# Will this change to a Trainium2 kernel pass its check?

The kernel runs 3 model parts in a row (gte, moonl, ernie) on the 8 cores of one Trainium2 chip. It is written with Tile and Bass and kept as a source tree under src/, which a build step joins into one file. The check builds it, runs it in the instruction-level simulator with the race detector on, and compares the outputs with a reference. The source before the change passes.

## The change

~~~diff
--- a/src/ernie/mlp.py
+++ b/src/ernie/mlp.py
@@ -14,6 +14,8 @@
             for t in range(8):
                 last = pe.matmul(out[:, f], w[:, t, f * 128 : f * 128 + 128], e.h2A[:, t, :], start=t == 0, stop=t == 7)
         last.then_inc(s.ep, 1)
+def pe_down(k):
+    pe, e, s = k.nc.tensor, k.e, k.s
     pe.wait_ge(s.eh, 2)
     y = k.bank.f32(7, 192).rearrange("p (t n) -> p t n", t=8)
     for m in range(8):
@@ -24,6 +26,8 @@
     act, e, s = k.nc.scalar, k.e, k.s
     act.wait_ge(s.ep, GATE)
     act.activation(e.eact[:], k.bank.f32(4, 72), ACT.Silu).then_inc(s.eh, 1)
+def act_part(k):
+    act, e, s = k.nc.scalar, k.e, k.s
     act.wait_ge(s.ep, DOWN)
     act.copy(e.epart[:], k.bank.f32(7, 192)).then_inc(s.ed, 1)
 def dve(k):
--- a/src/moonl/first.py
+++ b/src/moonl/first.py
@@ -70,7 +70,7 @@
         k.fill(1)
     last.then_inc(s.fd, 1)
     keys.pe(k, keys.REST)
-    k.fill(20)
+    k.fill(26)
     side.pe_rows(k)
 def act(k):
     act, m, s = k.nc.scalar, k.m, k.s
--- a/src/schedule.py
+++ b/src/schedule.py
@@ -83,8 +83,8 @@
     m_first.pool(k)
     e_oproj.pool(k)
     m_mlp.pool(k, (0, 1, 2))
+    m_rows.pool(k)
     e_mlp.pool(k)
-    m_rows.pool(k)
     m_rows.pool_done(k)
     for sem, sends in ((s.s_mpart, 3), (s.s_f2, 4), (s.sent, 17)):
         nc.gpsimd.wait_ge(sem, sends * SENT)
@@ -120,6 +120,7 @@
     e_oproj.pe(k)
     e_mlp.pe(k)
     m_rows.pe(k)
+    e_mlp.pe_down(k)
     e_mlp.finish_pe(k)
 def act(k):
     consts.act_loads(k)
@@ -146,6 +147,7 @@
     m_mlp.act_parts(k, (0, 1, 2))
     e_mlp.act(k)
     m_rows.act(k)
+    e_mlp.act_part(k)
     e_mlp.finish_act(k)
 def dve(k):
     k.pid_dve = k.nc.vector.partition_id()
@@ -175,11 +177,11 @@
     e_oproj.dve_rows(k)
     m_mlp.dve_own(k)
     e_oproj.dve_all(k)
-    e_mlp.dve(k)
     m_mlp.dve_sum(k)
     m_mlp.dve_last(k)
+    e_mlp.dve(k)
+    m_rows.dve(k)
     e_mlp.dve_part(k)
-    m_rows.dve(k)
     m_rows.dve_land(k)
     e_mlp.finish_dve(k)
 def run(tc, ins, outs):
~~~

## Review

The change splits e_mlp.pe and e_mlp.act in two and reorders m_rows against e_mlp on four engines. The first question is what order Pool and most of PE have in src/schedule.py before the change.

~~~text
$ cat -n src/schedule.py | sed -n '40,119p'
40	    items += [gate(s.s_lat, 4 * SENT), gate(s.up, 4)] + keys[3:] + [gate(s.mz, 1)] + down_w + e_loads.key_value_w(k)
41	    items += [gate(s.vp, 4)] + values[:3] + [gate(s.s_mmix, SENT)] + e_keys.gates(gate, s, 8) + queries[:2]
42	    items += [gate(s.s_h2, 3 * SENT)] + e_keys.gates(gate, s, 16) + queries[2:]
43	    last = [gate(s.s_f2, 4 * SENT)] + values[3:] + e_loads.out_w(k)
44	    return items, last + e_loads.gate_w(k) + e_keys.gates(gate, s, len(e_keys.GROUPS)) + e_loads.up_w(k) + e_loads.down_w(k)
45	def sp(k):
46	    nc, s = k.nc, k.s
47	    first = g_loads.inputs(k) + g_loads.out_w(k) + g_loads.gate_w(k) + g_loads.up_w(k) + g_loads.down_w(k)
48	    sizes = []
49	    stream.issue(k, first, sizes, bound=None)
50	    k.pid = nc.sync.partition_id()
51	    rest, last = loads(k)
52	    k.at = stream.places(first + rest + last)
53	    stream.issue(k, rest, sizes)
54	    stream.issue(k, last, sizes, stream.CALM)
55	    nc.sync.wait_ge(s.rw, 3)
56	    nc.sync.wait_ge(s.l0, 2 * FIRST_GOT)
57	    nc.sync.nop().then_inc(s.done0, 1)
58	def pool(k):
59	    nc, s = k.nc, k.s
60	    consts.pool(k)
61	    g_qkv.pool_fill(k)
62	    g_turn.pool(k)
63	    g_qkv.pool(k, k.g.wkh, k.g.wk, "wk")
64	    g_qkv.pool(k, k.g.wqh, k.g.wq, "wq")
65	    exchange.hello(k)
66	    consts.pool_loads(k)
67	    attention.pool(k, k.ga)
68	    g_attn.pool(k)
69	    g_oproj.pool(k)
70	    m_reorder.pool(k)
71	    m_first.pool_clear(k)
72	    g_mlp.pool(k)
73	    m_inp.pool(k)
74	    m_proj.pool(k)
75	    m_lift.pool(k)
76	    g_rows.pool(k)
77	    g_side.pool_parts(k)
78	    attention.pool(k, k.ma)
79	    e_mlp.clear(k)
80	    g_side.pool_sum(k)
81	    m_attn.pool(k)
82	    m_oproj.pool(k)
83	    m_first.pool(k)
84	    e_oproj.pool(k)
85	    m_mlp.pool(k, (0, 1, 2))
86	    e_mlp.pool(k)
87	    m_rows.pool(k)
88	    m_rows.pool_done(k)
89	    for sem, sends in ((s.s_mpart, 3), (s.s_f2, 4), (s.sent, 17)):
90	        nc.gpsimd.wait_ge(sem, sends * SENT)
91	def pe(k):
92	    k.pid_pe = k.nc.tensor.partition_id()
93	    k.nc.tensor.wait_ge(k.s.ones, 1)
94	    warm.keep(k, 6, 7)
95	    g_turn.pe(k, (0, 1, 2))
96	    g_turn.pe_biases(k)
97	    g_turn.pe_tables(k)
98	    g_qkv.pe(k, 0)
99	    g_turn.pe(k, (3, 4))
100	    g_qkv.pe(k, 1)
101	    g_qkv.pe(k, 2)
102	    g_qkv.pe_values(k)
103	    g_attn.pe(k, k.ga)
104	    g_turn.pe_own(k)
105	    params.pe(k)
106	    g_oproj.pe(k)
107	    g_mlp.pe(k)
108	    m_inp.pe(k)
109	    m_proj.pe(k)
110	    g_rows.pe(k)
111	    g_side.pe_down(k)
112	    e_keys.pe(k, e_keys.EARLY)
113	    m_lift.pe(k)
114	    m_attn.pe(k, k.ma)
115	    m_oproj.pe(k)
116	    k.fill.give(m_mlp.steps(k))
117	    m_first.pe(k)
118	    e_qkv.pe(k)
119	    e_attn.pe(k)
~~~

Lines 83 to 90 and 92 to 119 show the Pool order (m_mlp.pool, e_mlp.pool, m_rows.pool) and most of PE. The lines did not yet show Activation and DVE. What stands on those two engines up to the end of src/schedule.py?

~~~text
$ cat -n src/schedule.py | sed -n '119,198p'
119	    e_attn.pe(k)
120	    e_oproj.pe(k)
121	    e_mlp.pe(k)
122	    m_rows.pe(k)
123	    e_mlp.finish_pe(k)
124	def act(k):
125	    consts.act_loads(k)
126	    k.nc.scalar.preload_act_table_set("natural_log_exp_and_others")
127	    g_turn.act(k)
128	    g_qkv.act(k)
129	    attention.act(k, k.ga)
130	    g_turn.act_own(k)
131	    g_oproj.act(k)
132	    g_mlp.act(k)
133	    m_inp.act(k)
134	    m_proj.act(k)
135	    g_side.act_parts(k)
136	    e_keys.act(k, e_keys.EARLY)
137	    m_lift.act(k)
138	    attention.act(k, k.ma)
139	    m_oproj.act(k)
140	    m_first.act(k)
141	    e_qkv.act(k)
142	    m_mlp.act_up(k, (0,))
143	    e_attn.act(k)
144	    m_mlp.act_up(k, (1, 2))
145	    e_oproj.act(k)
146	    m_mlp.act_parts(k, (0, 1, 2))
147	    e_mlp.act(k)
148	    m_rows.act(k)
149	    e_mlp.finish_act(k)
150	def dve(k):
151	    k.pid_dve = k.nc.vector.partition_id()
152	    g_turn.dve(k)
153	    g_qkv.dve(k)
154	    attention.dve(k, k.ga)
155	    params.dve(k)
156	    g_oproj.dve(k)
157	    g_mlp.dve(k)
158	    m_inp.dve(k)
159	    g_side.dve_hidden(k)
160	    m_proj.dve(k)
161	    g_rows.dve(k)
162	    e_keys.dve(k, e_keys.EARLY)
163	    m_lift.dve(k)
164	    attention.dve(k, k.ma)
165	    m_oproj.dve(k)
166	    m_first.dve(k)
167	    e_qkv.dve(k)
168	    g_side.dve_rows(k)
169	    m_mlp.dve_up(k, (0,))
170	    e_qkv.dve_turn(k)
171	    e_attn.dve(k)
172	    e_attn.dve_mix(k)
173	    m_mlp.dve_up(k, (1, 2))
174	    e_oproj.dve(k)
175	    e_oproj.dve_rows(k)
176	    m_mlp.dve_own(k)
177	    e_oproj.dve_all(k)
178	    e_mlp.dve(k)
179	    m_mlp.dve_sum(k)
180	    m_mlp.dve_last(k)
181	    e_mlp.dve_part(k)
182	    m_rows.dve(k)
183	    m_rows.dve_land(k)
184	    e_mlp.finish_dve(k)
185	def run(tc, ins, outs):
186	    nc = tc.nc
187	    k = SimpleNamespace(tc=tc, nc=nc, ins=ins, outs=outs, s=sems.make(tc), bank=arena.Banks(nc), tables=consts.tables(nc), fill=fill.Fill())
188	    k.c, k.g, k.m, k.e = (arena.place(nc, p) for p in (consts.PLAN, g_plan.PLAN, m_plan.PLAN, e_plan.PLAN))
189	    s = k.s
190	    k.ga, k.ma = g_attn.describe(k), m_attn.describe(k)
191	    placed = [t[:] for part in (k.c, k.g, k.m, k.e) for t in vars(part).values()] + [k.bank.all[:]]
192	    rows = {s.done0: k.g.land0[:], s.done1: k.m.land1[:]}
193	    done = {(sem, 1): [t] for sem, t in rows.items()} | {(s.done2, 2): [t for t in placed if all(t.tensor.name != r.tensor.name for r in rows.values())]}
194	    with tc.tile_critical(name="layers", done=done):
195	        for program in (sp, pool, pe, act, dve):
196	            program(k)
197	    out = outs[0][:, :].rearrange("(j r) d -> j r d", r=8)
198	    out1 = outs[1][:, :].rearrange("(i r) d -> i r d", r=8)
~~~

Lines 147 to 148 show Activation running e_mlp.act then m_rows.act, and lines 178 to 184 show DVE running e_mlp.dve, m_mlp.dve_sum, dve_last, e_mlp.dve_part, m_rows.dve. What does each stage of src/ernie/mlp.py read, write, wait for and increment?

~~~text
$ cat -n src/ernie/mlp.py | sed -n '1,80p'
1	from src.common import exchange, warm
2	from src.common.exchange import FIRST_GOT
3	from src.common.isa import ACT, ALU
4	from src.common.stream import landed
5	from src.ernie.config import DOWN, FT, GATE, TOTAL, UP
6	def pe(k):
7	    pe, e, s = k.nc.tensor, k.e, k.s
8	    for name in ("ewg", "ewu", "ewd"):
9	        landed(k, pe, name)
10	    pe.wait_ge(s.er3, 2)
11	    for w, bank in ((e.ewg, 4), (e.ewu, 5)):
12	        out = k.bank.f32(bank, 72).rearrange("p (f n) -> p f n", f=FT)
13	        for f in range(FT):
14	            for t in range(8):
15	                last = pe.matmul(out[:, f], w[:, t, f * 128 : f * 128 + 128], e.h2A[:, t, :], start=t == 0, stop=t == 7)
16	        last.then_inc(s.ep, 1)
17	    pe.wait_ge(s.eh, 2)
18	    y = k.bank.f32(7, 192).rearrange("p (t n) -> p t n", t=8)
19	    for m in range(8):
20	        for f in range(FT):
21	            last = pe.matmul(y[:, m, :], e.ewd[:, f, m * 128 : m * 128 + 128], e.ehid[:, f, :], start=f == 0, stop=f == FT - 1)
22	    last.then_inc(s.ep, 1)
23	def act(k):
24	    act, e, s = k.nc.scalar, k.e, k.s
25	    act.wait_ge(s.ep, GATE)
26	    act.activation(e.eact[:], k.bank.f32(4, 72), ACT.Silu).then_inc(s.eh, 1)
27	    act.wait_ge(s.ep, DOWN)
28	    act.copy(e.epart[:], k.bank.f32(7, 192)).then_inc(s.ed, 1)
29	def dve(k):
30	    dve, e, s = k.nc.vector, k.e, k.s
31	    dve.wait_ge(s.ep, UP)
32	    dve.wait_ge(s.eh, 1)
33	    dve.tensor_tensor(e.ehid[:].rearrange("p f n -> p (f n)"), e.eact[:], k.bank.f32(5, 72), op=ALU.mult).then_inc(s.eh, 1)
34	def dve_part(k):
35	    dve, e, s = k.nc.vector, k.e, k.s
36	    dve.wait_ge(s.ed, 1)
37	    dve.tensor_copy(e.parts[:, 0, :], e.epart[:]).then_inc(s.ef, 1)
38	def clear(k):
39	    k.nc.gpsimd.wait_ge(k.s.ko, 2)
40	    k.nc.gpsimd.wait_ge(k.s.qo_d, 1)
41	    k.nc.gpsimd.wait_ge(k.s.qo_a, 1)
42	    k.nc.gpsimd.memset(k.e.x2A[:, 1:8, :], 0.0).then_inc(k.s.ones, 1)
43	    k.nc.gpsimd.memset(k.e.parts[:, 1:8, :], 0.0).then_inc(k.s.ones, 1)
44	    k.nc.gpsimd.wait_ge(k.s.ones, 7)
45	    k.nc.gpsimd.wait_ge(k.s.mz, 2)
46	def pool(k):
47	    e, s = k.e, k.s
48	    k.nc.gpsimd.wait_ge(s.ed, 1)
49	    exchange.to_first(k, [e.parts[:, r, :] for r in range(8)], e.epart[:], s.xf)
50	def finish_pe(k):
51	    pe, e, s = k.nc.tensor, k.e, k.s
52	    warm.keep(k, 6, 0)
53	    pe.wait_ge(s.ef, 2)
54	    pe.wait_ge(s.xf, FIRST_GOT)
55	    for r in range(8):
56	        last = pe.matmul(k.bank.f32(6, 192), k.c.id[:], e.parts[:, r, :], start=r == 0, stop=r == 7)
57	    last.then_inc(s.ep, 1)
58	    pe.wait_ge(s.ey, 1)
59	    for half in range(2):
60	        for t in range(4):
61	            last = pe.transpose(k.bank.bf(4 + half, 512, rows=(0, 24))[:, t * 128 : t * 128 + 128], e.yT[:, 4 * half + t, :], k.c.id[:])
62	        last.then_inc(s.rwp, 1)
63	def finish_dve(k):
64	    dve, e, s = k.nc.vector, k.e, k.s
65	    dve.wait_ge(s.x2A, FIRST_GOT)
66	    dve.wait_ge(s.ep, TOTAL)
67	    out = e.yT[:].rearrange("p t (i r) -> p t i r", i=3)
68	    dve.tensor_tensor(out, k.bank.f32(6, 192).rearrange("p (t i r) -> p t i r", t=8, r=8), e.x2A[:].rearrange("p r (t i) -> p t i r", t=8), op=ALU.add).then_inc(s.ey, 1)
69	    dve.wait_ge(s.rwp, 5)
70	    dve.tensor_copy(e.erows[:, 0:512], k.bank.bf(4, 512, rows=(0, 24))).then_inc(s.done2, 1)
71	def finish_act(k):
72	    act, e, s = k.nc.scalar, k.e, k.s
73	    act.wait_ge(s.rwp, 6)
74	    act.copy(e.erows[:, 512:1024], k.bank.bf(5, 512, rows=(0, 24))).then_inc(s.done2, 1)
~~~

The stage m_rows moves against e_mlp on four engines, so its own reads, writes and semaphores matter as well. Which module of src/ is imported under the name m_rows, and under which names are the other stages imported?

~~~text
$ grep -rnE import src/schedule.py
1:from types import SimpleNamespace
2:from src.common import arena, attention, consts, params, sems, stream
3:from src.common import exchange, fill, warm
4:from src.common.exchange import FIRST_GOT, SENT
5:from src.ernie import attn as e_attn
6:from src.ernie import keys as e_keys
7:from src.ernie import loads as e_loads
8:from src.ernie import mlp as e_mlp
9:from src.ernie import oproj as e_oproj
10:from src.ernie import plan as e_plan
11:from src.ernie import qkv as e_qkv
12:from src.gte import attn as g_attn
13:from src.gte import loads as g_loads
14:from src.gte import mlp as g_mlp
15:from src.gte import oproj as g_oproj
16:from src.gte import plan as g_plan
17:from src.gte import qkv as g_qkv
18:from src.gte import rows as g_rows
19:from src.gte import side as g_side
20:from src.gte import turn as g_turn
21:from src.moonl import attn as m_attn
22:from src.moonl import first as m_first
23:from src.moonl import inp as m_inp
24:from src.moonl import lift as m_lift
25:from src.moonl import loads as m_loads
26:from src.moonl import mlp as m_mlp
27:from src.moonl import oproj as m_oproj
28:from src.moonl import plan as m_plan
29:from src.moonl import proj as m_proj
30:from src.moonl import reorder as m_reorder
31:from src.moonl import rows as m_rows
~~~

src/ernie/mlp.py lines 17 to 22 put the down product in bank 7 after eh reaches 2, line 28 reads it on Activation and increments ed, for which line 36 waits on DVE, and line 31 of src/schedule.py imports m_rows from src.moonl.rows. Which banks, tiles and semaphores does src/moonl/rows.py use on each engine?

~~~text
$ cat -n src/moonl/rows.py | sed -n '1,80p'
1	from src.common import exchange
2	from src.common.exchange import FIRST_GOT
3	from src.moonl.mlp import P0
4	def landing(k, r):
5	    return k.m.land1[64 * (r // 4) : 64 * (r // 4) + 64, r % 4, :]
6	def half(k, x):
7	    return k.bank.bf(2 + x, 512, rows=(0, 64))
8	def pe(k):
9	    pe, m, s = k.nc.tensor, k.m, k.s
10	    pe.wait_ge(s.pt, P0 + 3)
11	    pe.wait_ge(s.y1, 1)
12	    for x in range(2):
13	        for t in range(4):
14	            last = pe.transpose(half(k, x)[:, t * 128 : t * 128 + 128], m.y1T[:, 4 * x + t, :], k.c.id[:])
15	        last.then_inc(s.rwp, 1)
16	def act(k):
17	    k.nc.scalar.wait_ge(k.s.rwp, 4)
18	    k.nc.scalar.copy(k.m.mrows[:, 512:1024], half(k, 1)).then_inc(k.s.rwa, 1)
19	def dve(k):
20	    k.nc.vector.wait_ge(k.s.rwp, 3)
21	    k.nc.vector.tensor_copy(k.m.mrows[:, 0:512], half(k, 0)).then_inc(k.s.rw, 1)
22	def dve_land(k):
23	    dve, m, s = k.nc.vector, k.m, k.s
24	    dve.wait_ge(s.rw, 4)
25	    dve.wait_ge(s.rwa, 1)
26	    dve.tensor_copy(landing(k, 0), m.mrows[:]).then_inc(s.rw, 1)
27	def pool(k):
28	    k.nc.gpsimd.wait_ge(k.s.rw, 4)
29	    k.nc.gpsimd.wait_ge(k.s.rwa, 1)
30	    exchange.to_first(k, [landing(k, r) for r in range(8)], k.m.mrows[:], k.s.l1)
31	def pool_done(k):
32	    pool, s = k.nc.gpsimd, k.s
33	    pool.wait_ge(s.rw, 5)
34	    pool.wait_ge(s.l1, FIRST_GOT)
35	    pool.sem_inc(s.done1, 1)
~~~

src/moonl/rows.py uses banks 2 and 3 (line 7), rwp 3 and 4, rw 4 and 5, rwa, l1, and line 10 waits for pt and line 11 for y1. The hazards are a cycle through eh, y1 and rwp, the fill of 26 steps, and bank reuse. What do the DVE and PE stages of src/moonl/mlp.py wait for?

~~~text
$ cat -n src/moonl/mlp.py | sed -n '1,80p'
1	from src.common import exchange, mlp, norms
2	from src.common.exchange import GOT
3	from src.common.isa import ALU
4	from src.moonl.config import CFG
5	G0, D0, P0, U0 = 4, 5, 4, 6
6	def steps(k):
7	    pe, m, s = k.nc.tensor, k.m, k.s
8	    pe.wait_ge(s.no, norms.H2)
9	    pe.wait_ge(s.xx2, 3 * GOT)
10	    for g in range(len(CFG.GROUPS)):
11	        yield from mlp.up_steps(k, CFG, m.h2[:], m.mwg, m.mwu, g, G0)
12	    yield from mlp.down_steps(k, CFG, m.mhid, m.mwd, G0)
13	def act_up(k, groups, back=True):
14	    k.nc.scalar.preload_act_table(CFG.FUNC)
15	    for g in groups:
16	        mlp.up_act(k, CFG, k.m.mact, g, G0)
17	    if back:
18	        k.nc.scalar.preload_act_table_set(norms.TABLES)
19	def act_parts(k, runs):
20	    for j in runs:
21	        mlp.part_act(k, CFG, k.m.mpart, j, D0)
22	def dve_up(k, groups):
23	    for g in groups:
24	        mlp.up_dve(k, CFG, k.m.mact, k.m.mhid, g, G0)
25	def dve_own(k):
26	    mlp.own_dve(k, CFG, k.m.x2[:].rearrange("p t n -> p (t n)"), k.m.mu[:], D0)
27	def dve_sum(k):
28	    m, s = k.m, k.s
29	    mlp.sum_dve(k, CFG, m.mu[:], m.mrecv, m.mu[:], (s.xp2_1, s.xp2_2, s.xp2_3), U0 + 1)
30	def dve_last(k):
31	    dve, m, s = k.nc.vector, k.m, k.s
32	    x = CFG.ORDER[2]
33	    dve.wait_ge(s.su, U0 + 3)
34	    dve.wait_ge((s.xp2_1, s.xp2_2, s.xp2_3)[x - 1], GOT)
35	    dve.tensor_tensor(m.y1T[:].rearrange("p t n -> p (t n)"), m.mu[:], m.mrecv[:, x - 1], op=ALU.add).then_inc(s.y1, 1)
36	def pool(k, runs):
37	    m, s = k.m, k.s
38	    for j in runs:
39	        x = CFG.ORDER[j]
40	        k.nc.gpsimd.wait_ge(s.pt, P0 + j + 1)
41	        exchange.to_die(k, [(x, m.mrecv[:, x - 1], m.mpart[:, x - 1], (s.xp2_1, s.xp2_2, s.xp2_3)[x - 1])], s.s_mpart)
~~~

The change raises k.fill(20) to k.fill(26) in src/moonl/first.py. What does that file's PE stage do around this line, and which fills stand before it?

~~~text
$ cat -n src/moonl/first.py | sed -n '30,109p'
30	    act, m, s = k.nc.scalar, k.m, k.s
31	    act.wait_ge(s.fx, 2)
32	    rms_act(k, 2, 1, own(k), columns(m.fsq[:]), m.frs[:], k.bank.f32(6, FIRST), 8, k.c.eps[:, 1:2])
33	def pe_squares(k):
34	    rms_pe(k, 2, 1, columns(k.m.fsq[:]), k.bank.f32(6, FIRST), range(8))
35	def dve_norm(k):
36	    dve, m, s = k.nc.vector, k.m, k.s
37	    dve.wait_ge(s.fx, 2)
38	    dve.tensor_tensor(columns(m.fxg[:]), own(k), cast(col(k, "moonl_g_m"), FIRST), op=ALU.mult).then_inc(s.ng, 1)
39	    dve.wait_ge(s.ng, 4)
40	    dve.wait_ge(s.nr, 4)
41	    dve.tensor_tensor(normed(k)[:, OWN], columns(m.fxg[:]), spread(m.frs[:], 1, 8), op=ALU.mult).then_inc(s.fh, 1)
42	def pool_send(k):
43	    m, s = k.m, k.s
44	    k.nc.gpsimd.wait_ge(s.fh, 1)
45	    exchange.to_die(k, [(x, m.hF[:, SLOT.index(x)], m.hF[:, OWN], s.xf1) for x in range(1, 4)], s.sent)
46	def pool_clear(k):
47	    k.nc.gpsimd.wait_ge(k.s.op, 1)
48	    k.nc.gpsimd.memset(k.m.mwd[:, 5], 0.0).then_inc(k.s.mz, 1)
49	    k.nc.gpsimd.memset(k.m.land1[:].bitcast(F32), 0.0).then_inc(k.s.mz, 1)
50	def pe(k):
51	    pe, m, s = k.nc.tensor, k.m, k.s
52	    for name in ("mwg", "mwu", "mwd"):
53	        landed(k, pe, name)
54	    pe.wait_ge(s.fh, 1)
55	    pe.wait_ge(s.xf1, 3 * GOT)
56	    for w, b in ((m.mwg, 4), (m.mwu, 5)):
57	        if b == 5:
58	            keys.copied(k, pe, keys.LAST[-1])
59	        out = k.bank.f32(b, len(HIDDEN) * COLS).rearrange("p (f b n) -> p f b n", f=len(HIDDEN), b=len(SLOT))
60	        for f, first in enumerate(HIDDEN):
61	            for t in range(8):
62	                last = pe.matmul(out[:, f], w[:, t, first : first + 128], normed(k)[:, :, t, :], start=t == 0, stop=t == 7)
63	        last.then_inc(s.fg, 1)
64	    side.pe_squares(k)
65	    pe.wait_ge(s.fa, 2)
66	    out = k.bank.f32(6, 8 * COLS).rearrange("p (m c) -> p m c", m=8)
67	    for f in range(len(HIDDEN)):
68	        for i in range(8):
69	            last = pe.matmul(out[:, i], m.mwd[:, f, i * 128 : i * 128 + 128], m.fhid[:, f, :], start=f == 0 and i == 0, stop=f == len(HIDDEN) - 1 and i == 7)
70	        k.fill(1)
71	    last.then_inc(s.fd, 1)
72	    keys.pe(k, keys.REST)
73	    k.fill(20)
74	    side.pe_rows(k)
75	def act(k):
76	    act, m, s = k.nc.scalar, k.m, k.s
77	    keys.act(k, keys.LAST)
78	    act.preload_act_table(CFG.FUNC)
79	    side.act_squares(k)
80	    act.wait_ge(s.fg, 1)
81	    act.activation(m.fact[:], k.bank.f32(4, len(HIDDEN) * COLS), CFG.FUNC).then_inc(s.fa, 1)
82	    act.preload_act_table_set(TABLES)
83	    side.act_rstd(k)
84	    keys.act(k, keys.REST)
85	def dve(k):
86	    dve, m, s = k.nc.vector, k.m, k.s
87	    dve.wait_ge(s.fg, 2)
88	    dve.wait_ge(s.fa, 1)
89	    dve.tensor_tensor(m.fhid[:].rearrange("p f c -> p (f c)"), m.fact[:], k.bank.f32(5, len(HIDDEN) * COLS), op=ALU.mult).then_inc(s.fa, 1)
90	    dve.wait_ge(s.fd, 1)
91	    dve.tensor_copy(m.fpart[:].rearrange("p b (m n) -> p b m n", m=8), down(k)).then_inc(s.fp, 1)
92	    for j, x in enumerate((0, 1)):
93	        b = SLOT.index(x)
94	        dve.tensor_tensor(columns(m.fu[:, j]), columns(residual(k)[:, b]), down(k)[:, b], op=ALU.add).then_inc(s.fs, 1)
95	    flat = lambda ap: ap.rearrange("p j n -> p (j n)")
96	    side.dve_out(k)
97	    for x in range(1, 4):
98	        dve.wait_ge(s.fs, x + 1)
99	        dve.wait_ge((s.xp3_1, s.xp3_2, s.xp3_3)[x - 1], 2 * GOT if x == 3 else GOT)
100	        out = k.e.x6[:].rearrange("p j t n -> p (j t n)") if x == 3 else flat(m.fu[:])
101	        dve.tensor_tensor(out, flat(m.fu[:]), flat(m.frecv[:, x - 1]), op=ALU.add).then_inc(s.y3 if x == 3 else s.fs, 1)
102	def pool(k):
103	    m, s = k.m, k.s
104	    k.nc.gpsimd.wait_ge(s.fp, 1)
105	    two, three = SLOT.index(2), SLOT.index(3)
106	    exchange.to_die(k, [(1, m.frecv[:, 0], m.fpart[:, 0:2], s.xp3_1), (2, m.frecv[:, 1], m.fpart[:, two : three + 1], s.xp3_2),
107	                        (3, m.frecv[:, 2, 0], m.fpart[:, three], s.xp3_3), (3, m.frecv[:, 2, 1], m.fpart[:, two], s.xp3_3)], s.s_f2)
108	    side.pool_rows(k)
~~~

Line 187 of src/schedule.py builds fill.Fill and line 116 gives it m_mlp.steps. How does src/common/fill.py take steps from that generator, and what happens when a call asks for more steps than remain?

~~~text
$ cat -n src/common/fill.py | sed -n '1,60p'
1	def run(steps):
2	    for _ in steps:
3	        pass
4	def some(steps, n):
5	    for _ in range(n):
6	        next(steps)
7	class Fill:
8	    def __init__(self):
9	        self.give(iter(()))
10	    def give(self, steps):
11	        self.steps, self.taken = steps, 0
12	    def __call__(self, n):
13	        for _ in range(n):
14	            self.taken += next(self.steps, self) is not self
15	    def beat(self, i, every):
16	        self(i % every == every - 1)
17	    def to(self, n):
18	        self(n - self.taken)
19	    def rest(self):
20	        run(self.steps)
~~~

src/common/fill.py lines 12 to 14 take n steps from the generator, with a default past its end. The fill of 26 therefore emits six further steps of m_mlp.steps ahead of side.pe_rows. What does each step of up_steps and down_steps in src/common/mlp.py hold, wait for and write?

~~~text
$ cat -n src/common/mlp.py | sed -n '1,80p'
1	from src.common.isa import ALU
2	SLOTS = 4
3	def bank(k, cfg, b, j):
4	    n = SLOTS * cfg.TOK
5	    return k.bank.f32(b, n, at=j * n)
6	def whole(k, cfg, b, g):
7	    return k.bank.f32(b, len(cfg.GROUPS[g]) * SLOTS * cfg.TOK)
8	def out(k, cfg, slot):
9	    return k.bank.f32(cfg.DOWN + slot, cfg.KT * cfg.TOK)
10	def up_steps(k, cfg, xp, wg, wu, g, g0):
11	    pe, s = k.nc.tensor, k.s
12	    if g >= 2:
13	        pe.wait_ge(s.hd, g0 + g - 1)
14	    for w, b, sem in ((wg, g % 2, s.gt), (wu, 2 + g % 2, s.up)):
15	        for j, f in enumerate(cfg.GROUPS[g]):
16	            first = cfg.TILES[f]
17	            dst = bank(k, cfg, b, j).rearrange("p (s n) -> p s n", s=SLOTS)
18	            for t in range(cfg.KT):
19	                last = pe.matmul(dst, w[:, t, first : first + 128], xp[:, :, t, :], start=t == 0, stop=t == cfg.KT - 1)
20	                if t == cfg.KT - 1 and f == cfg.GROUPS[g][-1]:
21	                    last.then_inc(sem, 1)
22	                yield
23	def up_act(k, cfg, buf, g, g0):
24	    act, s = k.nc.scalar, k.s
25	    src = whole(k, cfg, g % 2, g)
26	    act.wait_ge(s.gt, g0 + g + 1)
27	    if g >= 2:
28	        act.wait_ge(s.hd, g0 + g - 1)
29	    act.activation(buf[:, g % 2, : src.shape[1]], src, cfg.FUNC).then_inc(s.ga, 1)
30	def up_dve(k, cfg, buf, hid, g, g0):
31	    dve, s = k.nc.vector, k.s
32	    src, tiles = whole(k, cfg, 2 + g % 2, g), cfg.GROUPS[g]
33	    dve.wait_ge(s.up, g0 + g + 1)
34	    dve.wait_ge(s.ga, g0 + g + 1)
35	    dst = hid[:, tiles[0] : tiles[-1] + 1, :].rearrange("p m n -> p (m n)")
36	    dve.tensor_tensor(dst, buf[:, g % 2, : src.shape[1]], src, op=ALU.mult).then_inc(s.hd, 1)
37	def down_steps(k, cfg, hid, wd, g0):
38	    pe, s = k.nc.tensor, k.s
39	    for slot in cfg.ORDER:
40	        ps = out(k, cfg, slot)
41	        for g, tiles in enumerate(cfg.GROUPS):
42	            if slot == cfg.ORDER[0]:
43	                pe.wait_ge(s.hd, g0 + (max(g + 1, len(cfg.GROUPS) - 1) if cfg.DOWN < 4 else g + 1))
44	            for f in tiles:
45	                for m in range(cfg.KT):
46	                    last = pe.matmul(ps[:, m * cfg.TOK : (m + 1) * cfg.TOK], wd[:, f, m * 128 : (m + 1) * 128], hid[:, f, slot * cfg.TOK : (slot + 1) * cfg.TOK],
47	                                     start=f == 0 and m == 0, stop=f == len(cfg.TILES) - 1 and m == cfg.KT - 1)
48	                    if f == len(cfg.TILES) - 1 and m == cfg.KT - 1:
49	                        last.then_inc(s.dn, 1)
50	                    yield
51	def part_act(k, cfg, part, j, d0):
52	    act, s = k.nc.scalar, k.s
53	    x = cfg.ORDER[j]
54	    act.wait_ge(s.dn, d0 + j + 1)
55	    act.copy(part[:, x - 1], out(k, cfg, x)).then_inc(s.pt, 1)
56	def own_dve(k, cfg, x, u, d0):
57	    k.nc.vector.wait_ge(k.s.dn, d0 + SLOTS)
58	    k.nc.vector.tensor_tensor(u, x, out(k, cfg, 0), op=ALU.add).then_inc(k.s.su, 1)
59	def sum_dve(k, cfg, x, recv, u, arrived, u0):
60	    dve, s = k.nc.vector, k.s
61	    for j in range(2):
62	        slot = cfg.ORDER[j]
63	        dve.wait_ge(arrived[slot - 1], 16)
64	        if u0 + j:
65	            dve.wait_ge(s.su, u0 + j)
66	        dve.tensor_tensor(u, u if j else x, recv[:, slot - 1], op=ALU.add).then_inc(s.su, 1)
~~~

Which values do HIDDEN, CFG.GROUPS, ORDER and the other constants of src/moonl/config.py have, so that the steps can be counted?

~~~text
$ grep -rnE . src/moonl/config.py
1:from types import SimpleNamespace
2:from src.common.isa import ACT
3:KT, TOK = 8, 64
4:HIDDEN = [128 * f for f in range(5)] + [576]
5:GROUPS = [(0, 1), (2, 3), (4, 5)]
6:FIRST = 3
7:FUNC = ACT.Silu
8:SCALE = 0.132680694
9:BLOCKS = 4
10:CFG = SimpleNamespace(KT=KT, TOK=TOK, TILES=HIDDEN, GROUPS=GROUPS, FUNC=FUNC, DOWN=0, ORDER=(1, 3, 2, 0))
~~~

Each group has 2 weights times 2 tiles times 8 steps = 32, so step 65 opens with a wait for hd 5 and step 97 with one for hd 6 (src/common/mlp.py line 43, with DOWN 0). The fills before src/moonl/first.py ends become 6 + 26 = 32. How many steps does src/ernie/qkv.py add and what stands around them?

~~~text
$ cat -n src/ernie/qkv.py | sed -n '1,80p'
1	from src.common.consts import col
2	from src.common.isa import ACT, ALU, cast, spread
3	from src.common.norms import EH6, act_rstd
4	from src.common.stream import landed
5	from src.ernie.config import PROJ, SWAP
6	def act(k):
7	    act, e, s = k.nc.scalar, k.e, k.s
8	    act.wait_ge(s.y3, 1)
9	    act.activation(e.esq[:], e.x6[:], ACT.Square).then_inc(s.nq, 1)
10	    act.wait_ge(s.ns, 10)
11	    act_rstd(k, k.bank.f32(7, 6), 1024, k.c.eps[:, 1:2], 6, e.ers[:])
12	def pe(k):
13	    pe, e, s = k.nc.tensor, k.e, k.s
14	    pe.wait_ge(s.nq, 7)
15	    for t in range(8):
16	        last = pe.matmul(k.bank.f32(7, 6).rearrange("p (s n) -> p s n", s=2), k.c.ones[:], e.esq[:, :, t, :], start=t == 0, stop=t == 7)
17	    last.then_inc(s.ns, 1)
18	    k.fill(6)
19	    for name in ("ewk", "ewv", "ewq"):
20	        landed(k, pe, name)
21	    pe.wait_ge(s.no, EH6)
22	    ps = k.bank.f32(4, 60).rearrange("p (j s n) -> p j s n", j=10, s=2)
23	    for j in range(10):
24	        w, first = ((e.ewq, 128 * j), (e.ewk, 0), (e.ewv, 0))[max(0, j - 7)]
25	        for t in range(8):
26	            last = pe.matmul(ps[:, j], w[:, t, first : first + 128], e.eh6[:, :, t, :], start=t == 0, stop=t == 7)
27	            k.fill.beat(t, 5)
28	    last.then_inc(s.ep, 1)
29	    k.fill(3)
30	    pe.wait_ge(s.er, 1)
31	    pe.matmul(k.bank.f32(5, 54), k.c.swap_f[:], e.qk[:, 0:9].rearrange("p j n -> p (j n)"), start=True, stop=True).then_inc(s.ep, 1)
32	    k.fill(2)
33	def dve(k):
34	    dve, e, s = k.nc.vector, k.e, k.s
35	    dve.wait_ge(s.y3, 1)
36	    dve.tensor_tensor(e.exg[:], e.x6[:], spread(cast(col(k, "ernie_g_a"), 3), 1, 2), op=ALU.mult).then_inc(s.ng, 1)
37	    dve.wait_ge(s.ng, 7)
38	    dve.wait_ge(s.nr, 7)
39	    dve.tensor_tensor(e.eh6[:], e.exg[:], spread(e.ers[:].rearrange("p (s n) -> p s n", s=2), 2, 8), op=ALU.mult).then_inc(s.no, 1)
40	def dve_turn(k):
41	    dve, e, s = k.nc.vector, k.e, k.s
42	    dve.wait_ge(s.ep, PROJ)
43	    dve.tensor_copy(e.qk[:].rearrange("p j n -> p (j n)"), k.bank.f32(4, 60)).then_inc(s.er, 1)
44	    dve.wait_ge(s.er, 1)
45	    dve.tensor_scalar(e.et[:], e.qk[:, 0:9], k.c.ecs[:, 0:1], None, op0=ALU.mult).then_inc(s.er, 1)
46	    dve.wait_ge(s.er, 2)
47	    dve.wait_ge(s.ep, SWAP)
48	    dve.scalar_tensor_tensor(e.eq6[:].rearrange("p j n -> p (j n)"), k.bank.f32(5, 54), k.c.ecs[:, 1:2], e.et[:].rearrange("p j n -> p (j n)"), op0=ALU.mult, op1=ALU.add).then_inc(s.er, 1)
~~~

Group 1 writes its up product in bank 3 (src/common/mlp.py line 14) from step 49. src/ernie/qkv.py lines 18, 27 and 29 take the count to 32 + 6 + 10 + 3 = 51 before the er wait. The six added steps stand ahead of side.pe_rows in src/moonl/first.py line 74, which is in src/gte/side.py. Which bank does that stage write, and who reads it, with which waits?

~~~text
$ cat -n src/gte/side.py | sed -n '77,120p'
77	def dve_out(k):
78	    norms.ln_dve_out(k, 2, 3, k.g.cS[:], k.g.xgS[:], k.g.rsS[:], col(k, "gte_b_m"), ((k.g.y0S[:], slice(0, SIDE)),))
79	def turned(k):
80	    return k.bank.bf(3, 768, rows=(0, SIDE))
81	def pe_rows(k):
82	    pe, s = k.nc.tensor, k.s
83	    pe.wait_ge(s.kev_a, len(keys.ON_ACT))
84	    pe.wait_ge(s.kev_d, len(keys.ON_DVE))
85	    pe.wait_ge(s.no, norms.Y0S)
86	    for t in range(6):
87	        last = pe.transpose(turned(k)[:, t * 128 : t * 128 + 128], k.g.y0S[:, t, :], k.c.id[:])
88	    last.then_inc(s.rwp, 1)
89	def dve_rows(k):
90	    dve, g, s = k.nc.vector, k.g, k.s
91	    dve.wait_ge(s.rwp, 2)
92	    dve.tensor_copy(g.rows[64:80], turned(k)).then_inc(s.rw, 1)
93	    dve.wait_ge(s.rw, 2)
94	    dve.tensor_copy(g.land0[:, 0, :], g.rows[:]).then_inc(s.rw, 1)
95	def pool_rows(k):
96	    k.nc.gpsimd.wait_ge(k.s.rw, 2)
97	    exchange.to_first(k, [k.g.land0[64:80, r, :] for r in range(8)], k.g.rows[64:80], k.s.l0)
~~~

src/gte/side.py line 80 puts turned in bank 3, and line 92 reads it on DVE after rwp 2 (line 91). The order of PE against the reader of turned depends on what PE waits for in line 21 of src/ernie/qkv.py, which is no at EH6. Line 55 of src/schedule.py waits for rw after the loads are issued, so landed brings no order after the read either. Does the check report bank 3, steps 49 to 51, against dve_rows?

## Verdict

1. The change splits e_mlp around m_rows and raises the fill in src/moonl/first.py line 73 from 20 to 26.
2. Reorder: m_rows.pe waits for y1, set by dve_last, now ahead of e_mlp.dve. pe_down waits for eh 2, then act_part and dve_part follow through ep and ed. Pool waits for rw 4 and rwa before ed. No cycle appears. m_rows uses banks 2 and 3, e_mlp before its finish stages banks 4, 5 and 7. rwp 3 to 6 and ep keep their PE order.
3. Fill: a group has 32 steps (src/common/mlp.py lines 14 to 22). Group 1 writes bank 1 in steps 33 to 48 and bank 3 from step 49, with no wait.
4. Before: 6 + 20 + 6 + 10 + 3 = 45 steps stood ahead of the er wait (src/ernie/qkv.py line 30). dve_turn, which meets it, follows g_side.dve_rows on DVE, so bank 3 was read first.
5. Now 6 + 26 + 6 + 10 + 3 = 51, so steps 49 to 51 write bank 3 ahead of that wait. The last wait before them is no at EH6 (line 21), whose increment on DVE precedes dve_rows.
6. dve_rows reads turned, bank 3 columns 0 to 383 in fp32 (src/gte/side.py lines 80 and 92). Step 49 writes columns 0 to 255. Nothing orders them.
7. Step 65 needs hd 5, met before er.
8. The bank 3 race weighs most and should fire.

Forecast: data race.

## The check

~~~text
tile_stack_gte_moonl_ernie.py: 46 modules, 2116 lines
E   concourse.bass_interp.WorkerRaceCondition: Worker process crashed during simulation: 1 (exit code 1), 2 (exit code 1), 3 (exit code 1), 4 (exit code 1), 5 (exit code 1), 6 (exit code 1), 7 (exit code 1), 8 (exit code 1)
E   Worker 1 raised bass_rust.PsumBankConflict: PSUM bank conflict (core 0): PE WRITE(banks) and the earlier DVE READ(banks) both use PSUM bank 3, partitions 0-31, and nothing orders them: the earlier instruction is DVE instruction #150 and engine PE is only synchronized with DVE instructions through #149. Two engines may not access one 2048-byte PSUM bank within the same 32-partition quadrant at the same time, reads included and whether or not their bytes overlap (here partitions 0-15 on DVE and 0-127 on PE): the bank is one single-ported RAM per partition and the hardware does not arbitrate. On trn2 the NEFF runs to completion and NRT reports TRAINIUM_NC_ERROR_TYPE_PSUM_COLLISION (NRT_EXEC_COMPLETED_WITH_ERR, code 1004), a colliding read can return corrupted data and a colliding Activation or DVE write is mostly dropped; measured for every pairing of a PE write, an Activation read or write and a DVE read or write in one block, clean across quadrants and across banks. Order the two with a semaphore wait, or put them on different banks. (neuron-cc's scheduler fences such pairs, in a 
E   Prior Instruction I-10522 : DVE TensorCopy wait:S[rwp]>=2 out=[dt.bfloat16@timed_kernel/rows_144_set+49152:[[768, 16], [1, 768]]] in=[dt.bfloat16@banks_set+3072:[[8192, 16], [1, 768]]]  update:S[rw]++1 layer=timed_kernel
E   Current Instruction I-9377 :  PE Matmult out=[dt.float32@banks_set+1536:[[4096, 128], [1, 256]]] in=[dt.bfloat16@timed_kernel/h2_215_set:[[2048, 128], [512, 4], [1, 64]], dt.bfloat16@timed_kernel/mwu_180_set+256:[[5632, 128], [1, 128]]] start_tensor_calc=True stop_tensor_calc=False tile_size=(128, 128) tile_position=(0, 0)  layer=timed_kernel
E   Prior READ AP: PhysicalAccessPattern(ap=[[8192, 16], [1, 768]], offset=3072, dtype=dt.bfloat16, dynamic_ap_info=None, memref='banks', memsetref='banks_set', shape_register=None, bass_ap=None)
E   Current WRITE AP: PhysicalAccessPattern(ap=[[4096, 128], [1, 256]], offset=1536, dtype=dt.float32, dynamic_ap_info=None, memref='banks', memsetref='banks_set', shape_register=None, bass_ap=None)
E   Prior Instruction Traceback:
E     File "test_sim_stack_gte_moonl_ernie.py", line 1161, in test_tile_stack_gte_moonl_ernie
E       _rtest()
E     File "test_sim_stack_gte_moonl_ernie.py", line 867, in test_tile_stack_gte_moonl_ernie
E       _ret = tile_stack_gte_moonl_ernie_kernel(tc, ins, outs)
E     File "src/main.py:6, in tile_stack_gte_moonl_ernie_kernel
E       schedule__run(tc, ins, outs)
E     File "src/schedule.py:198, in schedule__run
E       program(k)
E     File "src/schedule.py:170, in schedule__dve
E       gte_side__dve_rows(k)
E     File "src/gte/side.py:92, in gte_side__dve_rows
E       dve.tensor_copy(g.rows[64:80], gte_side__turned(k)).then_inc(s.rw, 1)
E   Current Instruction Traceback:
E     File "test_sim_stack_gte_moonl_ernie.py", line 1161, in test_tile_stack_gte_moonl_ernie
E       _rtest()
E     File "test_sim_stack_gte_moonl_ernie.py", line 867, in test_tile_stack_gte_moonl_ernie
E       _ret = tile_stack_gte_moonl_ernie_kernel(tc, ins, outs)
E     File "src/main.py:6, in tile_stack_gte_moonl_ernie_kernel
E       schedule__run(tc, ins, outs)
E     File "src/schedule.py:198, in schedule__run
E       program(k)
E     File "src/schedule.py:118, in schedule__pe
E       ernie_qkv__pe(k)
E     File "src/ernie/qkv.py:29, in ernie_qkv__pe
E       k.fill(3)
E     File "src/common/fill.py:14, in __call__
E       self.taken += next(self.steps, self) is not self
E     File "src/moonl/mlp.py:11, in moonl_mlp__steps
E       yield from common_mlp__up_steps(k, moonl_config__CFG, m.h2[:], m.mwg, m.mwu, g, moonl_mlp__G0)
E     File "src/common/mlp.py:19, in common_mlp__up_steps
E       last = pe.matmul(dst, w[:, t, first : first + 128], xp[:, :, t, :], start=t == 0, stop=t == cfg.KT - 1)
E   (The other workers' errors are in this exception's `raised`, and on stderr.)
1 failed
~~~

## Finding the cause

The check reports the bank 3 write of src/ernie/qkv.py line 29 against the read of src/gte/side.py line 92. Steps 33 to 38 now also fall at line 18, ahead of the EH6 wait, and write bank 1. Which lines of src/moonl use PSUM banks, and does a reader of bank 1 stand there?

~~~text
$ grep -rnE 'bank\.(f32|bf)\(|bank\(' src/moonl
src/moonl/proj.py:13:        ps = k.bank.f32(bank, cols.stop - cols.start, rows=(0, 64))
src/moonl/proj.py:19:    pr = k.bank.f32(3, 256).rearrange("p (j n) -> p j n", j=4)
src/moonl/proj.py:20:    pn = k.bank.f32(2, 512).rearrange("p (j n) -> p j n", j=8)
src/moonl/proj.py:32:    pe.transpose(k.bank.bf(5, 64, rows=(64, 96)), m.kr[:], k.c.id[:64, :64]).then_inc(s.ltt, 1)
src/moonl/proj.py:35:        last = pe.transpose(k.bank.bf(6, 128)[:, 64 * t : 64 * t + 64], m.lat[:, t * 128 : t * 128 + 128], k.c.id[:64, :64])
src/moonl/proj.py:43:    act.activation(m.junk[:], k.bank.f32(1, 256, rows=(0, 64)), ACT.Square, accum_out=m.ss[:]).then_inc(s.la, 1)
src/moonl/proj.py:49:    act.copy(m.krT[64:96, :], k.bank.bf(5, 64, rows=(64, 96))).then_inc(s.lx, 1)
src/moonl/proj.py:51:    act.copy(m.qn[:].rearrange("p j n -> p (j n)"), k.bank.f32(2, 512)).then_inc(s.qx, 1)
src/moonl/proj.py:55:    pk = k.bank.f32(4, 32, rows=(0, 64))
src/moonl/proj.py:58:    dve.tensor_scalar(m.lat[:], k.bank.f32(1, 256, rows=(0, 64)), m.ss[:], None, op0=ALU.mult).then_inc(s.la, 1)
src/moonl/proj.py:60:    pl = k.bank.bf(6, 128).rearrange("p (t n) -> p t n", t=2)
src/moonl/proj.py:64:    halves = k.bank.f32(3, 256).rearrange("p (h x n) -> p h x n", h=2, x=2)
src/moonl/first.py:20:    return k.bank.f32(6, 8 * COLS).rearrange("p (m b n) -> p b m n", m=8, b=len(SLOT))
src/moonl/first.py:32:    rms_act(k, 2, 1, own(k), columns(m.fsq[:]), m.frs[:], k.bank.f32(6, FIRST), 8, k.c.eps[:, 1:2])
src/moonl/first.py:34:    rms_pe(k, 2, 1, columns(k.m.fsq[:]), k.bank.f32(6, FIRST), range(8))
src/moonl/first.py:59:        out = k.bank.f32(b, len(HIDDEN) * COLS).rearrange("p (f b n) -> p f b n", f=len(HIDDEN), b=len(SLOT))
src/moonl/first.py:66:    out = k.bank.f32(6, 8 * COLS).rearrange("p (m c) -> p m c", m=8)
src/moonl/first.py:81:    act.activation(m.fact[:], k.bank.f32(4, len(HIDDEN) * COLS), CFG.FUNC).then_inc(s.fa, 1)
src/moonl/first.py:89:    dve.tensor_tensor(m.fhid[:].rearrange("p f c -> p (f c)"), m.fact[:], k.bank.f32(5, len(HIDDEN) * COLS), op=ALU.mult).then_inc(s.fa, 1)
src/moonl/attn.py:8:        return k.bank.f32(n % 4, 128 * (n % 4 + 1))
src/moonl/attn.py:10:        return k.bank.f32(4 + b % 2, 512 - 128 * b)
src/moonl/attn.py:23:        return k.bank.f32(6 + h, 260).rearrange("p (b d) -> p b d", d=65)
src/moonl/rows.py:7:    return k.bank.bf(2 + x, 512, rows=(0, 64))
src/moonl/lift.py:14:            last = pe.matmul(k.bank.f32(h, 512, rows=(0, 64)), m.lift[:, t, h, 0:64], m.latP[:, t, :], start=t == 0, stop=t == 1)
src/moonl/lift.py:19:            last = pe.matmul(k.bank.f32(2, 512)[:, 128 * b : 128 * b + 128].rearrange("p (h e) -> p h e", h=2), m.latP[:, t, b * 128 : b * 128 + 128],
src/moonl/lift.py:26:        act.copy(m.mk[0:64, h, :], k.bank.f32(h, 512, rows=(0, 64))).then_inc(s.ke, 1)
src/moonl/lift.py:39:    dve.tensor_copy(m.mv[:, :, :, 0:64], k.bank.f32(2, 512).rearrange("p (b h e) -> p b h e", b=4, h=2)).then_inc(s.vv, 1)
src/moonl/inp.py:12:    rms_act(k, 2, 0, x(k, 0, 5), m.msq[:], m.mrs[:], k.bank.f32(0, 64), 8, k.c.eps[:, 1:2])
src/moonl/inp.py:16:    pt = k.bank.bf(5, 128)
src/moonl/inp.py:20:    rms_pe(k, 2, 0, m.msq[:], k.bank.f32(0, 64), TILES)
src/moonl/inp.py:29:    dve.tensor_copy(m.csT[:].rearrange("p j n -> p (j n)"), k.bank.bf(5, 128)).then_inc(s.mtc, 1)
src/moonl/oproj.py:12:    return k.bank.f32(0, 512).rearrange("p (t n) -> p t n", t=8)
src/moonl/oproj.py:21:        last = pe.transpose(k.bank.bf(6, 512)[:, 64 * r : 64 * r + 64], m.mixR[:, r, :], k.c.id[:64, :64])
src/moonl/oproj.py:30:    rms_pe(k, 2, 2, m.sq2[:], k.bank.f32(1, 64), range(8))
src/moonl/oproj.py:37:    k.nc.scalar.copy(m.mixT[:].rearrange("p r n -> p (r n)"), k.bank.bf(6, 512)).then_inc(s.mtd, 1)
src/moonl/oproj.py:40:    rms_act(k, 2, 2, m.x2[:], m.sq2[:], m.rs2[:], k.bank.f32(1, 64), 8, k.c.eps[:, 1:2])
~~~

src/gte/side.py line 92 makes rw 2, after rw 1, both on DVE. A PE wait on rw is a candidate cure. Which lines of src/gte place tiles in bank 1, and through which calls?

~~~text
$ grep -rnE 'sums\(k\)|bank\.(f32|bf)\((1|bank|b)\b|BANKS' src
src/gte/side.py:10:    return k.bank.f32(bank, len(HIDDEN) * COLS)
src/gte/side.py:63:def sums(k):
src/gte/side.py:64:    return k.bank.f32(6, SIDE, at=256), k.bank.f32(1, SIDE, at=256)
src/gte/side.py:66:    norms.ln_pe_mean(k, [(k.s.zb, 3, k.g.zbS[:])], sums(k)[0])
src/gte/side.py:68:    norms.ln_dve_center(k, 2, 3, k.g.zS[:], k.g.cS[:], sums(k)[0])
src/gte/side.py:74:    norms.ln_pe_squares(k, 2, 3, k.g.sqS[:], sums(k)[1])
src/gte/side.py:76:    norms.ln_act_rstd(k, 2, 3, 768, k.g.rsS[:], sums(k)[1], k.c.eps[:, 0:1])
src/gte/turn.py:45:        last = pe.transpose(k.bank.bf(1, 480)[:, 80 * t : 80 * t + 80], g.xo[:, t * 128 : t * 128 + 128], k.c.id[:80, :80])
src/gte/turn.py:77:    k.nc.scalar.copy(k.g.xoT[:].rearrange("p t n -> p (t n)"), k.bank.bf(1, 480)).then_inc(k.s.own, 1)
src/gte/qkv.py:4:BANKS = ((4, 5), (6, 7), (0, 1))
src/gte/qkv.py:5:VBANKS = ((2, (0, 1)), (3, (2, 3)), (4, (4,)))
src/gte/qkv.py:7:    return k.bank.f32(BANKS[b][part], 320)
src/gte/qkv.py:9:    bank, tiles = VBANKS[i]
src/gte/qkv.py:10:    return k.bank.f32(bank, 192 * len(tiles)).rearrange("p (t n) -> p t n", n=192)
src/gte/qkv.py:35:    for i, (_, tiles) in enumerate(VBANKS):
src/gte/qkv.py:52:    for i, (_, tiles) in enumerate(VBANKS):
src/gte/oproj.py:9:    return k.bank.f32(bank, 80), k.bank.f32(bank, 80, at=80)
src/ernie/mlp.py:12:        out = k.bank.f32(bank, 72).rearrange("p (f n) -> p f n", f=FT)
src/ernie/attn.py:7:    return k.bank.f32(b, COLS * n).rearrange("p (t c) -> p t c", c=COLS)
src/ernie/keys.py:4:BANKS = {EARLY: (4, 5, 6, 7), LATE: (2, 3, 4, 7), LAST: (2, 3, 7, 5), REST: (4,)}
src/ernie/keys.py:9:    part = next(x for x in BANKS if g in x)
src/ernie/keys.py:10:    banks, i = BANKS[part], g - part[0]
src/moonl/proj.py:13:        ps = k.bank.f32(bank, cols.stop - cols.start, rows=(0, 64))
src/moonl/proj.py:43:    act.activation(m.junk[:], k.bank.f32(1, 256, rows=(0, 64)), ACT.Square, accum_out=m.ss[:]).then_inc(s.la, 1)
src/moonl/proj.py:58:    dve.tensor_scalar(m.lat[:], k.bank.f32(1, 256, rows=(0, 64)), m.ss[:], None, op0=ALU.mult).then_inc(s.la, 1)
src/moonl/first.py:59:        out = k.bank.f32(b, len(HIDDEN) * COLS).rearrange("p (f b n) -> p f b n", f=len(HIDDEN), b=len(SLOT))
src/moonl/oproj.py:30:    rms_pe(k, 2, 2, m.sq2[:], k.bank.f32(1, 64), range(8))
src/moonl/oproj.py:40:    rms_act(k, 2, 2, m.x2[:], m.sq2[:], m.rs2[:], k.bank.f32(1, 64), 8, k.c.eps[:, 1:2])
src/common/warm.py:4:        k.nc.tensor.matmul(k.bank.f32(bank, 512).rearrange("p (x n) -> p x n", x=4), k.c.ones[:], spread(k.c.ones[:], 1, 4), start=True, stop=True)
src/common/mlp.py:5:    return k.bank.f32(b, n, at=j * n)
src/common/mlp.py:7:    return k.bank.f32(b, len(cfg.GROUPS[g]) * SLOTS * cfg.TOK)
~~~

The wait on rw must not close a cycle and the stages ahead of dve_rows on DVE must not need later PE work. At src/schedule.py line 167, e_qkv.dve stands ahead of it. Where are dve_rows and pe_rows called in src/?

~~~text
$ grep -rnE 'dve_rows|pe_rows|pool_rows|dve_total|dve_center|pe_mean|s\.y3' src
src/gte/side.py:60:def dve_total(k):
src/gte/side.py:65:def pe_mean(k):
src/gte/side.py:66:    norms.ln_pe_mean(k, [(k.s.zb, 3, k.g.zbS[:])], sums(k)[0])
src/gte/side.py:67:def dve_center(k):
src/gte/side.py:68:    norms.ln_dve_center(k, 2, 3, k.g.zS[:], k.g.cS[:], sums(k)[0])
src/gte/side.py:81:def pe_rows(k):
src/gte/side.py:89:def dve_rows(k):
src/gte/side.py:95:def pool_rows(k):
src/gte/mlp.py:27:    norms.ln_pe_mean(k, [(s.zb, 2, tiles(g.vb[:])), (s.xp1_3, GOT, tiles(g.psum[:, 2]))], mean[:, 0:MAIN])
src/gte/mlp.py:56:    norms.ln_dve_center(k, 1, 0, z, c, sums(k, 0)[0][:, 0:MAIN])
src/gte/oproj.py:32:    norms.ln_pe_mean(k, [(s.zb, 1, g.zb[:])], mean)
src/gte/oproj.py:55:    norms.ln_dve_center(k, 0, 0, g.z[:], g.c[:], sums(k, 1)[0])
src/ernie/qkv.py:8:    act.wait_ge(s.y3, 1)
src/ernie/qkv.py:35:    dve.wait_ge(s.y3, 1)
src/ernie/oproj.py:53:def dve_rows(k):
src/moonl/first.py:74:    side.pe_rows(k)
src/moonl/first.py:101:        dve.tensor_tensor(out, flat(m.fu[:]), flat(m.frecv[:, x - 1]), op=ALU.add).then_inc(s.y3 if x == 3 else s.fs, 1)
src/moonl/first.py:108:    side.pool_rows(k)
src/moonl/oproj.py:32:    side.pe_mean(k)
src/moonl/oproj.py:44:    side.dve_total(k)
src/moonl/oproj.py:54:    side.dve_center(k)
src/schedule.py:170:    g_side.dve_rows(k)
src/schedule.py:177:    e_oproj.dve_rows(k)
src/common/norms.py:14:def ln_pe_mean(k, srcs, out):
src/common/norms.py:35:def ln_dve_center(k, ln, rms, z, c, total):
~~~

Bank 1 has the side sums (src/gte/side.py line 64) and the rms of src/moonl/oproj.py line 40 as late readers; PE waits for no at H2 and Y0S ahead of steps 33 to 38. The calls show dve_rows on DVE at src/schedule.py line 170 after e_qkv.dve. Does one PE wait for rw 2 ahead of step 49 let the check pass?

The message names a PE Matmult into bank 3, issued by k.fill(3) in src/ernie/qkv.py line 29, and the earlier DVE TensorCopy of src/gte/side.py line 92, unordered. k.fill(26) in src/moonl/first.py line 73 set it off. With the six fills of line 70, PE has taken 32 steps there, then 6 and 10 in src/ernie/qkv.py, so line 29 issues steps 49 to 51. Step 49 opens the up product of group 1, which src/common/mlp.py line 14 puts in bank 3. With 20, the count at line 29 ended at 45, and step 49 came after the er wait of line 30, which dve_turn meets after dve_rows. The wait at line 21 for EH6 orders PE with DVE just before dve_rows.

~~~diff
--- a/src/ernie/qkv.py
+++ b/src/ernie/qkv.py
@@ -26,6 +26,7 @@
             last = pe.matmul(ps[:, j], w[:, t, first : first + 128], e.eh6[:, :, t, :], start=t == 0, stop=t == 7)
             k.fill.beat(t, 5)
     last.then_inc(s.ep, 1)
+    pe.wait_ge(s.rw, 2)
     k.fill(3)
     pe.wait_ge(s.er, 1)
     pe.matmul(k.bank.f32(5, 54), k.c.swap_f[:], e.qk[:, 0:9].rearrange("p j n -> p (j n)"), start=True, stop=True).then_inc(s.ep, 1)
~~~

The check should pass: rw reaches 2 when dve_rows has read bank 3. Its needs, rwp 2 and e_qkv.dve ahead of it, are met by PE work that precedes the new wait, so no cycle arises, and the 26 fills and the moved e_mlp stages stay as the change set them.

~~~text
tile_stack_gte_moonl_ernie.py: 46 modules, 2117 lines
Relative error of output 0 in the simulator: 3.686e-03
Relative error of output 1 in the simulator: 6.474e-03
Relative error of output 2 in the simulator: 8.266e-03
1 passed
~~~

## Why

With k.fill(26) in src/moonl/first.py, 6 + 26 + 6 + 10 = 48 steps of m_mlp.steps precede k.fill(3) in src/ernie/qkv.py, so that call issues steps 49 to 51. They write group 1's up product into bank 3, from which g_side.dve_rows reads turned on DVE. The er wait comes after that fill, and the run raised PsumBankConflict on this pair, PE being synchronized with DVE only through instruction #149 while the read is #150. A PE wait for rw 2 ahead of k.fill(3) made the check pass, with the 26 fills and the reordered stages kept.

In these versions, this pair on bank 3 held where PE issued step 49 after a wait for er 1 or rw 2, which DVE meets no earlier than the dve_rows read, and failed where neither stood ahead of it.

Read before the verdict: src/schedule.py:40-119, src/schedule.py:119-198, src/ernie/mlp.py:1-80, src/moonl/rows.py:1-80, src/moonl/mlp.py:1-80, src/moonl/first.py:30-109, src/common/fill.py:1-60, src/common/mlp.py:1-80, src/ernie/qkv.py:1-80, src/gte/side.py:77-120.
